# Will this change to a Trainium2 kernel pass its check?

The kernel runs 3 model parts in a row (falcon, hunyuan, whisper) on the 8 cores of one Trainium2 chip. It is written with Tile and Bass and kept as a source tree under src/, which a build step joins into one file. The check builds it, runs it in the instruction-level simulator with the race detector on, and compares the outputs with a reference. The source before the change passes.

## The change

~~~diff
--- a/src/common/consts.py
+++ b/src/common/consts.py
@@ -14,8 +14,8 @@
         def pick(out, step, compare, fill):
             nc.gpsimd.affine_select(out=out[:], in_=zero[:], pattern=[[step, 128]], compare_op=compare,
                                     fill=fill, base=0, channel_multiplier=-step)
-        pick(self.ident32, 1, ALU.not_equal, 1.0)
-        nc.vector.tensor_copy(self.ident[:], self.ident32[:])
+        pick(self.ident, 1, ALU.not_equal, 1.0)
         pick(self.upper, -1, ALU.is_ge, NEG)
         pick(self.lower, 1, ALU.is_ge, NEG)
+        pick(self.ident32, 1, ALU.not_equal, 1.0)
 
--- a/src/common/ffn.py
+++ b/src/common/ffn.py
@@ -59,7 +59,7 @@
         if us == SENT:
             return
         yield us
-def lagged(gens, lag):
+def lagged(gens, lag, before_last=None):
     waiting = []
     for gen in gens:
         yield from until_sent(gen)
@@ -67,5 +67,7 @@
         if len(waiting) > lag:
             yield from waiting.pop(0)
     for gen in waiting:
+        if before_last and gen is waiting[-1]:
+            before_last()
         yield from gen
 
--- a/src/falcon/ffn.py
+++ b/src/falcon/ffn.py
@@ -24,10 +24,7 @@
         return self.sums.run(pieces, m0, count, rows, close, *how, early=early)
     def first(self, *how):
         gens = [self.run(self.next, m0, count, slice(0, OWN2), *how, early=True) for m0, count in FIRST]
-        yield from lagged(gens[:-1], 1)
-        yield from until_sent(gens[-1])
-        self.env.fill(7.0)
-        yield from gens[-1]
+        yield from lagged(gens, 2, lambda: self.env.fill(7.0))
     def later(self, *how):
         gens = [self.run(self.next, m0, count, slice(0, OWN2), *how) for m0, count in LATER]
         gens += [self.run(self.rest, m0, 8, slice(OWN2, OWN2 + REST), *how) for m0 in (0, 8)]
--- a/src/falcon/stages.py
+++ b/src/falcon/stages.py
@@ -117,8 +117,7 @@
     def up(self, between):
         env = self.env
         for q, (h, hid) in enumerate(zip(self.alls, (self.hid_x[:, :, 0:256], self.hid_x[:, :, 256:512], self.hid_y, self.hid_b))):
-            if q == 3:
-                between()
+            between.get(q, lambda: None)()
             ffn.up(env, self.cols, h, hid, (0, 1, 2, 3))
         env.stream.done(*[f"f_wup{k}" for k in range(0, KD, 4)])
     def down_first(self, hand_over):
--- a/src/hunyuan/modulate.py
+++ b/src/hunyuan/modulate.py
@@ -36,21 +36,22 @@
     nc.gpsimd.dma_start(out=mine[:].unsqueeze(0), in_=out[:])
     env.exchange.gather(every[:], mine[:], "R e -> S (R e)", "side")
     return every
-def fetch(env, every, span, temp, bank):
+def fetch(env, every, span, temp):
+    raw = env.tile("h_mod_raw", [6 * KD, 128], F32, temp)
+    env.stream.small(raw[:], every[:].rearrange("(k p) -> k p", p=128))
+    gates = []
+    for j in (2, 5):
+        g = env.tile(f"h_gate{j}", [OWN, D], F32, span)
+        env.stream.small(g[:], every[D * j:D * j + D].unsqueeze(0).broadcast_to([OWN, D]))
+        gates.append(g)
+    return raw, gates
+def columns(env, raw, span, bank):
     nc = env.nc
-    raw = env.tile("h_mod_raw", [6 * KD, 128], F32, temp)
-    nc.gpsimd.dma_start(out=raw[:], in_=every[:].rearrange("(k p) -> k p", p=128))
     cols = env.tile("h_mod_col", [128, 6 * KD], F32, span)
     ps = env.bank("h_mod_turn", [128, 6 * KD], F32, bank)
     nc.tensor.transpose(ps[:], raw[:], env.consts.ident32[0:6 * KD, 0:6 * KD])
     nc.vector.tensor_copy(cols[:], ps[:])
     for j in (1, 4):
         nc.vector.tensor_scalar_add(cols[:, KD * j:KD * j + KD], cols[:, KD * j:KD * j + KD], 1.0)
-    gates = []
-    for j in (2, 5):
-        g = env.tile(f"h_gate{j}", [OWN, D], F32, span)
-        nc.gpsimd.dma_start(out=g[:], in_=every[D * j:D * j + D].unsqueeze(0).broadcast_to([OWN, D]))
-        gates.append(g)
-    part = {j: cols[:, KD * j:KD * j + KD] for j in range(6)}
-    return part, gates
+    return [cols[:, KD * j:KD * j + KD] for j in range(6)]
 
--- a/src/hunyuan/plan.py
+++ b/src/hunyuan/plan.py
@@ -1,6 +1,6 @@
 from src.common.stream import columns, rows, side_by_side
 from src.common.types import ALL
-from src.hunyuan.config import D, E, KD, KM, MH
+from src.hunyuan.config import D, KD, KM, MH
 SPEC = {
     "hunyuan_w_mod": (None, ALL), "hunyuan_b_mod": (ALL,),
     **{f"hunyuan_w_{n}": (None, ALL) for n in ("q", "k", "v", "ck", "cv", "up")},
@@ -14,8 +14,7 @@
     return [columns(f"h_wup{m}", ins["hunyuan_w_up"], 128 * m, 384, KD) for m in range(0, MH, 3)]
 def loads(ins):
     out = [side_by_side("h_wqkv", [ins[f"hunyuan_w_{n}"] for n in "qkv"], KD)]
-    out += [rows(f"h_wo{r}", ins["hunyuan_w_o"], 2 * E * r, 2, p=E) for r in range(8)]
-    out += [rows(f"h_w{n}{k}", ins[f"hunyuan_w_{n}"], 128 * k, 1) for n in ("cq", "co") for k in range(KD)]
+    out += [rows(f"h_w{n}{k}", ins[f"hunyuan_w_{n}"], 128 * k, 1) for n in ("o", "cq", "co") for k in range(KD)]
     out += up_loads(ins)[1:]
     out += [rows(f"h_wdn{m}", ins["hunyuan_w_down"], 128 * m, 2) for m in range(0, MH, 2)]
     assert KD * 128 == D
--- a/src/hunyuan/self_attn.py
+++ b/src/hunyuan/self_attn.py
@@ -5,9 +5,10 @@
 class SelfAttention:
     def __init__(self, env, q, k, v, span, exps):
         self.env, self.q, self.k, self.v = env, q, k, v
-        self.low, self.inv = ([env.tile(n, [128, TILES], F32, span) for _ in range(MINE)] for n in ("h_low", "h_inv"))
+        self.low = [env.tile("h_low", [128, TILES], F32, span) for _ in range(MINE)]
+        self.inv = [env.tile("h_inv", [OWN, 8], F32, span) for _ in range(MINE)]
         self.pad = [env.tile("h_pad", [128, TILES, M_ROW + 2], BF, span) for _ in range(MINE)]
-        self.rows = env.tile("h_rows", [128, TILES, MINE, E], BF, span)
+        self.rows = env.tile("h_rows", [OWN, 8, MINE, E], BF, span)
         self.p_at = [span.start for span in exps]
         for t in self.pad:
             env.nc.gpsimd.memset(t[:], 0.0)
@@ -35,14 +36,8 @@
             yield 0.4
         def sums():
             for c in range(2):
-                tiles = slice(3 * c, 3 * c + 3)
-                yield from weigh(env, lambda i: [(j, p[:, j, 128 * i:128 * i + 128]) for j in range(TILES)],
-                                 lambda j: v[:, j, head, 0:E + 1], tiles, E, self.rows[:, tiles, head, :], self.inv[head][:, tiles], out_banks[c])
+                owners = slice(4 * c, 4 * c + 4)
+                yield from weigh(env, lambda r: [(j, p[:, j, OWN * r:OWN * r + OWN]) for j in range(TILES)],
+                                 lambda j: v[:, j, head, 0:E + 1], owners, E, self.rows[:, owners, head, :], self.inv[head][:, owners], out_banks[c])
         self.pending = sums()
-    def turn(self, head, out, bank):
-        env, nc = self.env, self.env.nc
-        ps = env.bank("h_turn_ps", [128, T], BF, bank)
-        for i in range(TILES):
-            nc.tensor.transpose(ps[0:E, 128 * i:128 * i + 128], self.rows[:, i, head, :], env.consts.ident[:])
-        env.evac.copy(out, ps[0:E, :].rearrange("p (r t) -> p r t", t=OWN))
 
--- a/src/hunyuan/stages.py
+++ b/src/hunyuan/stages.py
@@ -6,7 +6,7 @@
 from src.common.owners import BLOCKS, MORE, NEXT, rows_in_order
 from src.common.turn import turn_all
 from src.common.types import ALU, BF, F32
-from src.common.vectors import Columns, add_row, row, rows_of
+from src.common.vectors import Columns, row, rows_of
 from src.hunyuan import cross, cross_kv, modulate, plan, qkv
 from src.hunyuan.config import (BLOCKS3, CHUNKS, D, E, EPS, HEADS, KD, M_ROW, MEM, MH, MINE, N4, OWN, ROOT, SCALE, T,
                                 TILES, V_W)
@@ -44,9 +44,13 @@
         self.finish_kv = yield from cross_kv.run(env, *self.text, self.gain["ckn"], self.k_all, self.v_all, temp, banks)
         every = yield from modulate.compute(env, silu, self.cond[1], span, banks)
         self.mod_at = every, keep.sub(keep.left), span
+    def send_before(self):
+        every, span, temp = self.mod_at
+        raw, self.gates = modulate.fetch(self.env, every, span, temp)
+        self.finish_kv()
+        self.mod_at = raw, span
     def modulation(self, bank):
-        self.finish_kv()
-        self.mod, self.gates = modulate.fetch(self.env, *self.mod_at, bank)
+        self.mod = modulate.columns(self.env, *self.mod_at, bank)
     def attention_input(self, x):
         env, ins, temp = self.env, self.env.ins, self.map.tail.again()
         self.x = x
@@ -63,8 +67,7 @@
         env, nc, span = self.env, self.env.nc, self.map.qkv.again()
         q, k = (env.tile(n, [128, MINE, T], BF, span) for n in ("h_q", "h_k"))
         v = env.tile("h_v", [128, TILES, MINE, V_W], BF, span)
-        self.mixes = [env.tile("h_mix", [E, 8, OWN], BF, span) for _ in range(MINE)]
-        self.all_mix = [env.tile("h_all_mix", [E, 8, OWN], BF, span) for _ in range(MINE)]
+        self.mix = env.tile("h_mix", [OWN, 8, MINE, E], BF, span)
         nc.gpsimd.memset(q[64:128, :, :], 0.0)
         nc.gpsimd.memset(k[64:128, :, :], 0.0)
         nc.gpsimd.memset(k[M_ROW:M_ROW + 2, :, :], 1.0)
@@ -72,26 +75,28 @@
         project = qkv.Project(env, self.h, self.rows[0], (self.gain["qn"], self.gain["kn"]), q, k, v, self.map.exps)
         ps = project.multiply(0, (0, 1, 2, 3), 4)
         for pair in range(qkv.PAIRS):
-            if pair == 0:
-                between()
             n = project.norm(pair, ps)
             if pair + 1 < qkv.PAIRS:
                 ps = project.multiply(pair + 1, (0, 1, 2, 3), 4)
             else:
                 env.stream.done("h_wqkv")
+                env.fill(3.0)
+            if pair == 0:
+                between()
+            else:
+                env.fill(2.0)
             project.turn(pair, n, (5, 6))
         self.att = SelfAttention(env, q, k, v, self.map.pads.again(), self.map.exps)
     def attention(self, whisper):
-        env, att, mixes, all_mix, span = self.env, self.att, self.mixes, self.all_mix, self.map.late_x.again()
+        env, nc, att, mix, span = self.env, self.env.nc, self.att, self.mix, self.map.late_x.again()
         self.x1, self.xb_at = env.tile("h_x1", [OWN, D], F32, span), span.take(D * 2)
         self.xb = env.tile("h_xb", [OWN, D], BF, self.xb_at)
         b_cq, b_co = (row(env, f"h_b{n}", env.ins[f"hunyuan_b_{n}"], span) for n in ("cq", "co"))
         self.late_rows = b_cq, b_co, row(env, "h_bdown", env.ins["hunyuan_b_down"], self.map.b_down.again())
         def close(head):
-            with env.exchange.open(all_mix[head][:]) as ex:
+            with env.exchange.open(mix[:, :, head, :]) as ex:
                 run(att.pending)
-                att.turn(head, mixes[head][:], 6)
-                ex.all_to_all(mixes[head][:])
+                ex.all_to_all(att.rows[:, :, head, :])
         run(att.row_max(0, (0, 2)))
         env.fill(1.5)
         att.max_rows(0, 6)
@@ -106,32 +111,22 @@
         whisper.make_room()
         whisper.fetch()
         env.filler.add(whisper.before((6, 7)))
-        self.project_mix(all_mix)
-    def project_mix(self, all_mix):
-        env, nc, x, gate = self.env, self.env.nc, self.x, self.gates[0]
-        temp = env.tile("h_gated", [OWN, D], F32, self.map.qkv.start)
-        ps = [env.bank("h_y_ps", [OWN, width], F32, b) for b, (_, width) in enumerate(BLOCKS3)]
-        def add(r, i, n, stop):
+        flat, mix_t = mix[:].rearrange("p r h e -> p (r h e)"), env.tile("h_mixt", [128, KD, OWN], BF, self.map.exps[1].start)
+        temp = env.tile("h_gated", [OWN, D], F32, self.map.exps[0].start)
+        for i, (k0, count) in enumerate(((0, 4), (4, 4), (8, 3))):
+            turn_all(env, mix_t[:, k0:k0 + count, :], flat[:, 128 * k0:], OWN, 128, count, (4 + i % 2,))
+        def take(n, ps):
             at, width = BLOCKS3[n]
-            nc.tensor.matmul(ps[n][:], all_mix[i][:, r, :], env.stream.take(f"h_wo{r}")[:, i, at:at + width], start=False, stop=stop)
-        for n, (at, width) in enumerate(BLOCKS3):
-            add_row(env, ps[n][:], self.rows[1][:, at:at + width], OWN)
-        for r in range(8):
-            for n in range(3):
-                add(r, 0, n, False)
-        for n, (at, width) in enumerate(BLOCKS3):
-            for r in range(8):
-                add(r, 1, n, r == 7)
             c = slice(at, at + width)
-            nc.vector.tensor_tensor(temp[:, c], ps[n][:], gate[:, c], ALU.mult)
-            nc.vector.tensor_tensor(self.xb[:, c], temp[:, c], x[:, c], ALU.add)
-            nc.gpsimd.tensor_tensor(self.x1[:, c], temp[:, c], x[:, c], ALU.add)
-        env.stream.done(*[f"h_wo{r}" for r in range(8)])
+            nc.vector.tensor_tensor(temp[:, c], ps, self.gates[0][:, c], ALU.mult)
+            nc.vector.tensor_tensor(self.xb[:, c], temp[:, c], self.x[:, c], ALU.add)
+            nc.gpsimd.tensor_tensor(self.x1[:, c], temp[:, c], self.x[:, c], ALU.add)
+        names = [f"h_wo{k}" for k in range(KD)]
+        cross.output(env, mix_t, lambda k: env.stream.take(names[k])[:, 0, :], self.rows[1], names, take, (0, 1, 2))
     def cross_attention(self):
         env, nc = self.env, self.env.nc
         span = self.map.cross.again()
         env.stream.side(self.w_up0, self.map.qkv.start)
-        env.fill(2.0)
         b_cq, b_co, self.b_down = self.late_rows
         x_t, mix_t = (env.tile(n, [128, KD, OWN], BF, span) for n in ("h_xt", "h_mixt"))
         q_t = env.tile("h_cq", [128, HEADS, OWN], BF, span)
--- a/src/schedule.py
+++ b/src/schedule.py
@@ -32,10 +32,10 @@
     env.filler.add(hunyuan.before(sbuf_map.hall.again(), (6, 7)))
     falcon.output()
     falcon.send()
-    def between():
+    def send_before():
         env.filler.finish()
-        hunyuan.modulation(6)
-    falcon.up(between)
+        hunyuan.send_before()
+    falcon.up({1: send_before, 3: lambda: hunyuan.modulation(6)})
     falcon.down_first(sbuf_map.hand.again())
     whisper.fetch_vectors()
     hunyuan.attention_input(falcon.y[0:OWN, 0:D])
~~~

## Review

The question is how the self-attention, the modulation and the mix tiles are placed in the first part of src/hunyuan/stages.py.

~~~text
$ cat -n src/hunyuan/stages.py | sed -n '1,80p'
1	from contextlib import contextmanager
2	from src.common.arena import Span
3	from src.common.ffn import until_sent
4	from src.common.norms import inv_sqrt, norm_turn, normalize
5	from src.common.order import merge, run
6	from src.common.owners import BLOCKS, MORE, NEXT, rows_in_order
7	from src.common.turn import turn_all
8	from src.common.types import ALU, BF, F32
9	from src.common.vectors import Columns, add_row, row, rows_of
10	from src.hunyuan import cross, cross_kv, modulate, plan, qkv
11	from src.hunyuan.config import (BLOCKS3, CHUNKS, D, E, EPS, HEADS, KD, M_ROW, MEM, MH, MINE, N4, OWN, ROOT, SCALE, T,
12	                                TILES, V_W)
13	from src.hunyuan.ffn import ALL_CHUNKS, Part
14	from src.hunyuan.self_attn import SelfAttention
15	class Hunyuan:
16	    def __init__(self, env, sbuf_map):
17	        self.env, self.map = env, sbuf_map
18	        keep = sbuf_map.keep.again()
19	        self.small = keep.sub(1024)
20	        self.keep = keep.sub(keep.left)
21	    def fetch(self, temp):
22	        env, ins = self.env, self.env.ins
23	        w_mod, w_ckv = plan.loads_before(ins)
24	        env.stream.side(w_ckv, temp)
25	        self.text = cross_kv.inputs(env, temp)
26	        self.cond = modulate.inputs(env, temp)
27	        self.w_up0 = plan.up_loads(ins)[0]
28	        self.vec = (Columns(env, "h_gain", [(n, ins[f"hunyuan_g_{n}"], E) for n in ("qn", "kn", "cqn", "ckn")], self.small),
29	                    Columns(env, "h_bup", [("b", ins["hunyuan_b_up"], 128)], self.small))
30	        env.stream.side(w_mod, self.keep.start)
31	    def before(self, temp, banks):
32	        env, keep = self.env, self.keep
33	        span = temp.sub(6 * 1024)
34	        temp = temp.sub(temp.left)
35	        self.k_all = env.tile("h_k_all", [E, 8, MINE, MEM], BF, keep)
36	        self.v_all = env.tile("h_v_all", [128, 8, 2, MINE, V_W], BF, keep)
37	        g = self.vec[0].turn(self.small, banks[0])
38	        for n in g:
39	            env.nc.vector.tensor_scalar_mul(g[n], g[n], ROOT * (SCALE if "q" in n else 1.0))
40	        self.gain = {n: v[0:E, :] for n, v in g.items()}
41	        self.b_up = self.vec[1].turn(self.small, banks[1])["b"]
42	        yield 0.1
43	        silu = modulate.condition(env, self.cond[0], span, banks[0])
44	        self.finish_kv = yield from cross_kv.run(env, *self.text, self.gain["ckn"], self.k_all, self.v_all, temp, banks)
45	        every = yield from modulate.compute(env, silu, self.cond[1], span, banks)
46	        self.mod_at = every, keep.sub(keep.left), span
47	    def modulation(self, bank):
48	        self.finish_kv()
49	        self.mod, self.gates = modulate.fetch(self.env, *self.mod_at, bank)
50	    def attention_input(self, x):
51	        env, ins, temp = self.env, self.env.ins, self.map.tail.again()
52	        self.x = x
53	        self.rows = rows_of(env, "h_bqkv", [ins[f"hunyuan_b_{n}"] for n in "qkv"], temp), row(env, "h_bo", ins["hunyuan_b_o"], temp)
54	        mine = env.tile("h_ht", [128, KD, OWN], BF, temp)
55	        self.h = env.tile("h_hall", [128, KD, T], BF, self.map.hall.start)
56	        @contextmanager
57	        def opened():
58	            with env.exchange.open(self.h[:].rearrange("p k (r t) -> p k r t", t=OWN)) as ex:
59	                yield lambda: ex.gather(mine[:], "R p k t -> S p k R t")
60	        norm_turn(env, mine, x, EPS, self.mod[1], self.mod[0], temp, "h_n1", (0, 1), 6.0, opened)
61	        env.stream.hold(self.h[:])
62	    def projections(self, between):
63	        env, nc, span = self.env, self.env.nc, self.map.qkv.again()
64	        q, k = (env.tile(n, [128, MINE, T], BF, span) for n in ("h_q", "h_k"))
65	        v = env.tile("h_v", [128, TILES, MINE, V_W], BF, span)
66	        self.mixes = [env.tile("h_mix", [E, 8, OWN], BF, span) for _ in range(MINE)]
67	        self.all_mix = [env.tile("h_all_mix", [E, 8, OWN], BF, span) for _ in range(MINE)]
68	        nc.gpsimd.memset(q[64:128, :, :], 0.0)
69	        nc.gpsimd.memset(k[64:128, :, :], 0.0)
70	        nc.gpsimd.memset(k[M_ROW:M_ROW + 2, :, :], 1.0)
71	        nc.gpsimd.memset(v[:, :, :, E:V_W], 1.0)
72	        project = qkv.Project(env, self.h, self.rows[0], (self.gain["qn"], self.gain["kn"]), q, k, v, self.map.exps)
73	        ps = project.multiply(0, (0, 1, 2, 3), 4)
74	        for pair in range(qkv.PAIRS):
75	            if pair == 0:
76	                between()
77	            n = project.norm(pair, ps)
78	            if pair + 1 < qkv.PAIRS:
79	                ps = project.multiply(pair + 1, (0, 1, 2, 3), 4)
80	            else:
~~~

The question is which spans the attention, the output projection and the cross attention use, and which tiles come after them.

~~~text
$ cat -n src/hunyuan/stages.py | sed -n '81,160p'
81	                env.stream.done("h_wqkv")
82	            project.turn(pair, n, (5, 6))
83	        self.att = SelfAttention(env, q, k, v, self.map.pads.again(), self.map.exps)
84	    def attention(self, whisper):
85	        env, att, mixes, all_mix, span = self.env, self.att, self.mixes, self.all_mix, self.map.late_x.again()
86	        self.x1, self.xb_at = env.tile("h_x1", [OWN, D], F32, span), span.take(D * 2)
87	        self.xb = env.tile("h_xb", [OWN, D], BF, self.xb_at)
88	        b_cq, b_co = (row(env, f"h_b{n}", env.ins[f"hunyuan_b_{n}"], span) for n in ("cq", "co"))
89	        self.late_rows = b_cq, b_co, row(env, "h_bdown", env.ins["hunyuan_b_down"], self.map.b_down.again())
90	        def close(head):
91	            with env.exchange.open(all_mix[head][:]) as ex:
92	                run(att.pending)
93	                att.turn(head, mixes[head][:], 6)
94	                ex.all_to_all(mixes[head][:])
95	        run(att.row_max(0, (0, 2)))
96	        env.fill(1.5)
97	        att.max_rows(0, 6)
98	        env.fill(1.0)
99	        merge(att.head(0, (2,), (4, 5)), att.row_max(1, (0,)), 1)
100	        att.max_rows(1, 6)
101	        close(0)
102	        run(att.head(1, (0, 2), (4, 5)))
103	        env.fill(0.5)
104	        close(1)
105	        env.filler.finish()
106	        whisper.make_room()
107	        whisper.fetch()
108	        env.filler.add(whisper.before((6, 7)))
109	        self.project_mix(all_mix)
110	    def project_mix(self, all_mix):
111	        env, nc, x, gate = self.env, self.env.nc, self.x, self.gates[0]
112	        temp = env.tile("h_gated", [OWN, D], F32, self.map.qkv.start)
113	        ps = [env.bank("h_y_ps", [OWN, width], F32, b) for b, (_, width) in enumerate(BLOCKS3)]
114	        def add(r, i, n, stop):
115	            at, width = BLOCKS3[n]
116	            nc.tensor.matmul(ps[n][:], all_mix[i][:, r, :], env.stream.take(f"h_wo{r}")[:, i, at:at + width], start=False, stop=stop)
117	        for n, (at, width) in enumerate(BLOCKS3):
118	            add_row(env, ps[n][:], self.rows[1][:, at:at + width], OWN)
119	        for r in range(8):
120	            for n in range(3):
121	                add(r, 0, n, False)
122	        for n, (at, width) in enumerate(BLOCKS3):
123	            for r in range(8):
124	                add(r, 1, n, r == 7)
125	            c = slice(at, at + width)
126	            nc.vector.tensor_tensor(temp[:, c], ps[n][:], gate[:, c], ALU.mult)
127	            nc.vector.tensor_tensor(self.xb[:, c], temp[:, c], x[:, c], ALU.add)
128	            nc.gpsimd.tensor_tensor(self.x1[:, c], temp[:, c], x[:, c], ALU.add)
129	        env.stream.done(*[f"h_wo{r}" for r in range(8)])
130	    def cross_attention(self):
131	        env, nc = self.env, self.env.nc
132	        span = self.map.cross.again()
133	        env.stream.side(self.w_up0, self.map.qkv.start)
134	        env.fill(2.0)
135	        b_cq, b_co, self.b_down = self.late_rows
136	        x_t, mix_t = (env.tile(n, [128, KD, OWN], BF, span) for n in ("h_xt", "h_mixt"))
137	        q_t = env.tile("h_cq", [128, HEADS, OWN], BF, span)
138	        mix = env.tile("h_cmix", [OWN, HEADS, E], BF, span)
139	        self.stats = env.tile("h_n3_st", [OWN, 3, 6], F32, span)
140	        temp = span.sub(15 * 1024)
141	        for k0, count in ((0, 4), (4, 4), (8, 3)):
142	            turn_all(env, x_t[:, k0:k0 + count, :], self.xb[:, 128 * k0:], OWN, 128, count, (4, 5))
143	        cross.queries(env, x_t, b_cq, self.gain["cqn"], q_t, temp.again(), (0, 1, 2, 3), (4, 5))
144	        att = cross.Attend(env, q_t, self.k_all, self.v_all, mix, temp.again())
145	        flat, done = mix[:].rearrange("p h e -> p (h e)"), 0
146	        att.scores(0, 0)
147	        for g in range(HEADS // 4):
148	            if g + 1 < HEADS // 4:
149	                att.scores(g + 1, 2 * ((g + 1) % 2))
150	            env.fill(1.5)
151	            att.sums(g, 4, 5)
152	            upto = (g + 1) * N4 // 128
153	            turn_all(env, mix_t[:, done:upto, :], flat[:, 128 * done:], OWN, 128, upto - done, (4,))
154	            done = upto
155	        def take(n, ps):
156	            at, width = BLOCKS3[n]
157	            c = slice(at, at + width)
158	            nc.vector.tensor_tensor(self.x1[:, c], ps, self.x1[:, c], ALU.add)
159	            nc.vector.bn_stats(self.stats[:, n, :], self.x1[:, c])
160	        names = [f"h_wco{k}" for k in range(KD)]
~~~

The byte map of SBUF decides which tiles share memory. The question is where qkv, exps, late_x, pads, tail, hall and keep lie, and how large each is.

~~~text
$ cat -n src/sbuf_map.py | sed -n '1,40p'
1	from src.common.arena import Span
2	from src.falcon.ffn import RECVS, SENDS, SLOT
3	TOTAL = 212736
4	CONST, RING, HAND, KEEP = 2560, 57 * 1024, 5632, 27 * 1024
5	SMALL, ATT = 10 * 1024, 25088
6	HALL = 16896
7	X1 = 8192
8	class SbufMap:
9	    def __init__(self):
10	        span = Span(0, TOTAL, "sbuf")
11	        self.const, self.ring = span.sub(CONST, "constants"), span.sub(RING, "ring")
12	        self.hand = span.sub(HAND, "hand-over")
13	        self.keep = span.sub(KEEP, "kept")
14	        self.work = work = span.sub(span.left, "work")
15	        w, rest = work.start, work.start + SMALL + ATT
16	        assert ATT == HALL + X1
17	        def at(start, size, name):
18	            assert start + size <= work.end, name
19	            return Span(start, size, name)
20	        self.hall = at(w + SMALL, HALL, "h of all tokens")
21	        self.late_x = at(rest, 16384, "x1, xb and rows")
22	        p0 = rest + 16384
23	        quarter = (SENDS + RECVS) * SLOT // 4
24	        self.exps = at(p0, quarter, "P of head 0"), at(p0 + 2 * quarter, quarter, "P of head 1")
25	        self.pads = at(p0 + quarter, quarter, "self attention")
26	        self.mem = at(p0 + 3 * quarter, quarter, "audio frames")
27	        self.qkv = at(p0 + 4 * quarter, 14592, "q, k, v and mix")
28	        self.b_down = at(self.qkv.end, 3072, "row of w_down")
29	        self.tail = at(work.end - 12288, 12288, "rows and first norm")
30	        self.cross = at(p0, 3 * quarter, "cross attention")
31	        assert self.b_down.end <= self.tail.start
32	        self.audio = at(w, SMALL + HALL - 2560, "cross keys and values")
33	        self.audio_w = at(w + SMALL + HALL, 8192, "w_ck"), at(work.end - 8192, 8192, "w_cv")
34	        self.frames_t = self.audio.end, self.qkv.start + 11008
35	        self.next = at(p0, 10752, "rows for the next layer")
36	        self.more = at(p0 + 10752, HALL, "the other rows, gathered")
37	        self.more_hid = at(self.audio.end, 2560 + 8192, "hidden of the other rows")
38	        self.small3 = at(self.keep.start, 8192 + 5760, "third layer's small tiles")
39	        self.rows3 = at(self.mem.start, quarter, "third layer's rows")
40	        self.temp3 = self.tail
~~~

In src/sbuf_map.py lines 24-30, the map puts exps, pads, mem, qkv and cross at p0 onward; cross covers exps and pads but not qkv. The qkv span holds 14592 bytes. The next question is what MINE, TILES, T, KD, V_W and E are, to total the qkv tiles.

~~~text
$ cat -n src/hunyuan/config.py | sed -n '1,16p'
1	from src.common.owners import OWN2
2	T, D, HID = 768, 1408, 6144
3	OWN, TILES = OWN2, 6
4	HEADS, E = 16, 88
5	MINE = 2
6	KD, MH = D // 128, HID // 8 // 128
7	MEM, MEM_D = 256, 1024
8	KM = MEM_D // 128
9	EPS = 1e-6
10	SCALE = 0.106600358
11	ROOT = float(E) ** 0.5
12	N4 = D // 4
13	BLOCKS3 = ((0, 512), (512, 512), (1024, 384))
14	CHUNKS = ((0, 3), (3, 3), (6, 3), (9, 2))
15	M_ROW = 96
16	V_W = E + 2
~~~

T is 768, TILES 6, MINE 2, E 88 and V_W 90. The next question is how large SENDS, RECVS and SLOT are, since (SENDS + RECVS) * SLOT // 4 bounds the pads and exps spans, and what first and run do.

~~~text
$ cat -n src/falcon/ffn.py | sed -n '1,43p'
1	from src.common import ffn
2	from src.common.ffn import lagged, until_sent
3	from src.common.owners import OWN2, REST
4	from src.common.types import ALU
5	from src.falcon.config import KD, MH, NEXT_M, PIECE
6	FIRST = ((0, 3), (3, 3), (6, 3), (9, 2))
7	LATER = ((NEXT_M, 3), (NEXT_M + 3, 2))
8	SLOT, SENDS, RECVS = 3 * OWN2 * 8 * 2, 4, 4
9	def up(env, cols, h, hid, banks):
10	    for m in range(MH):
11	        ffn.up(env, lambda k: env.stream.take(f"f_wup{k // 4 * 4}")[:, k % 4, 128 * m:128 * m + 128], KD, h, slice(0, 8), m, hid,
12	               cols["b_up"][:, m:m + 1], banks[m % len(banks)])
13	def piece(hid, at, q):
14	    return (hid, lambda send, j: send[:, :, j, at:at + PIECE * q].rearrange("p r (q t) -> p q r t", q=q),
15	            lambda ps: ps.rearrange("p (q r t) -> p q r t", q=q, t=PIECE))
16	class Down:
17	    def __init__(self, env, b_down, x1, y, hid_x, hid_y, hid_b, send_at, recv_at):
18	        self.env, self.x1, self.y = env, x1, y
19	        self.sums = ffn.Sums(env, lambda m, c: env.stream.take(f"f_wdn{m // 2 * 2}")[:, m % 2, c], MH, b_down, send_at, recv_at)
20	        self.next, self.rest = [piece(hid_x, 0, 2), piece(hid_y, 2 * PIECE, 1)], [piece(hid_b, 0, 1)]
21	    def run(self, pieces, m0, count, rows, *how, early=False):
22	        def close(ps, c):
23	            self.env.nc.vector.tensor_tensor(self.y[rows, c], ps, self.x1[rows, c], ALU.add)
24	        return self.sums.run(pieces, m0, count, rows, close, *how, early=early)
25	    def first(self, *how):
26	        gens = [self.run(self.next, m0, count, slice(0, OWN2), *how, early=True) for m0, count in FIRST]
27	        yield from lagged(gens[:-1], 1)
28	        yield from until_sent(gens[-1])
29	        self.env.fill(7.0)
30	        yield from gens[-1]
31	    def later(self, *how):
32	        gens = [self.run(self.next, m0, count, slice(0, OWN2), *how) for m0, count in LATER]
33	        gens += [self.run(self.rest, m0, 8, slice(OWN2, OWN2 + REST), *how) for m0 in (0, 8)]
34	        return Later(gens)
35	class Later:
36	    def __init__(self, gens):
37	        self.gens = gens
38	    def products(self):
39	        for gen in self.gens:
40	            yield from until_sent(gen)
41	    def sums(self, which):
42	        for gen in self.gens[which]:
43	            yield from gen
~~~

SLOT is 4608 bytes, so each quarter is 4 + 4 slots over 4, or 9216 bytes. The question now is how Sums, until_sent and lagged pair sends and receives in src/common/ffn.py, because the change holds two generators waiting.

~~~text
$ cat -n src/common/ffn.py | sed -n '1,70p'
1	from contextlib import nullcontext
2	from src.common.order import pe_us
3	from src.common.types import ACTF, BF, F32
4	from src.common.vectors import add_row
5	SENT = 0.0
6	def up(env, weight, kd, h, cores, m, hid, bias, bank):
7	    nc, t = env.nc, h.shape[3]
8	    n = cores.stop - cores.start
9	    ps = env.bank("up_ps", [128, n, t], F32, bank)
10	    for k in range(kd):
11	        nc.tensor.matmul(ps[:], weight(k), h[:, cores, k, :], start=k == 0, stop=k == kd - 1)
12	    nc.scalar.activation(hid[:, m, :], ps[:].rearrange("p r t -> p (r t)"), ACTF.Gelu_apprx_tanh, bias=bias)
13	    return pe_us(kd * n * t)
14	def down(env, weight, mh, hid, bank):
15	    ps = env.bank("dn_ps", [128, hid.shape[2]], F32, bank)
16	    for m in range(mh):
17	        env.nc.tensor.matmul(ps[:], weight(m), hid[:, m, :], start=m == 0, stop=m == mh - 1)
18	    return ps
19	def total(env, recv, bias, rows, bank):
20	    nc, count, n = env.nc, recv.shape[2], rows.stop - rows.start
21	    ps = env.bank("sum_ps", [128, 128 * count], F32, bank)
22	    add_row(env, ps[rows, :], bias, n)
23	    for j in range(count):
24	        for r in range(8):
25	            nc.tensor.matmul(ps[rows, 128 * j:128 * j + 128], recv[:, r, j, :], env.consts.ident[:],
26	                             start=False, stop=j == count - 1 and r == 7)
27	    return ps[rows, :]
28	class Sums:
29	    def __init__(self, env, weight, mh, bias, send_at, recv_at):
30	        self.env, self.weight, self.mh, self.bias = env, weight, mh, bias
31	        self.send_at, self.recv_at, self.n = send_at, recv_at, 0
32	    def run(self, pieces, m0, count, rows, close, banks, sum_banks, stream=None, early=False):
33	        env, t, n = self.env, rows.stop - rows.start, 0
34	        send = env.tile("send", [128, 8, count, t], BF, self.send_at[self.n % len(self.send_at)])
35	        recv = env.tile("recv", [128, 8, count, t], BF, self.recv_at[self.n % len(self.recv_at)])
36	        flat = "p r j t -> p r (j t)"
37	        to = recv[:].rearrange(flat)
38	        self.n += 1
39	        with env.exchange.open(to, stream=stream) if early else nullcontext() as ex:
40	            for j in range(count):
41	                c = slice(128 * (m0 + j), 128 * (m0 + j) + 128)
42	                for hid, place, view in pieces:
43	                    ps = down(env, lambda m: self.weight(m, c), self.mh, hid, banks[n % len(banks)])
44	                    n += 1
45	                    env.evac.copy(place(send, j), view(ps[:]))
46	                    yield pe_us(self.mh * hid.shape[2])
47	            if early:
48	                ex.all_to_all(send[:].rearrange(flat))
49	        if not early:
50	            env.exchange.all_to_all(to, send[:].rearrange(flat), stream=stream)
51	        yield SENT
52	        for j in range(0, count, 4):
53	            k = min(4, count - j)
54	            c = slice(128 * (m0 + j), 128 * (m0 + j + k))
55	            close(total(env, recv[:, :, j:j + k, :], self.bias[:, c], rows, sum_banks[(j // 4) % len(sum_banks)]), c)
56	            yield pe_us(8 * k * 128)
57	def until_sent(gen):
58	    for us in gen:
59	        if us == SENT:
60	            return
61	        yield us
62	def lagged(gens, lag):
63	    waiting = []
64	    for gen in gens:
65	        yield from until_sent(gen)
66	        waiting.append(gen)
67	        if len(waiting) > lag:
68	            yield from waiting.pop(0)
69	    for gen in waiting:
70	        yield from gen
~~~

The hazards are the overlap of mix with later tiles, two shared_outs in one tile, three pending receives and ring room. The question is what the deferred finish_kv call writes in cross_kv.py, because the change moves it behind the gate loads.

~~~text
$ cat -n src/hunyuan/cross_kv.py | sed -n '1,35p'
1	from src.common.norms import head_norm
2	from src.common.turn import turn_all
3	from src.common.types import BF, F32
4	from src.common.vectors import add_row, rows_of
5	from src.hunyuan.config import E, EPS, KM, MEM, MEM_D, MINE, V_W
6	def inputs(env, temp):
7	    mem = env.tile("h_mem", [128, 2, MEM_D], BF, temp)
8	    env.stream.load(mem[:], env.ins["hunyuan_mem"][:, :].rearrange("(j p) c -> p j c", p=128))
9	    return mem, rows_of(env, "h_bckv", [env.ins["hunyuan_b_ck"], env.ins["hunyuan_b_cv"]], temp)
10	def run(env, mem, bias, gain, k_all, v_all, temp, banks):
11	    nc = env.nc
12	    mem_t = env.tile("h_mem_t", [128, 2, KM, 128], BF, temp)
13	    k_mine = env.tile("h_k_mine", [E, MINE, MEM], BF, temp)
14	    v_mine = env.tile("h_v_mine", [128, 2, MINE, V_W], BF, temp)
15	    nc.vector.memset(v_mine[:], 1.0)
16	    w, norms = env.stream.take("h_wckv"), []
17	    for j in range(2):
18	        turn_all(env, mem_t[:, j, :, :], mem[:, j, :], 128, 128, KM, banks[j:j + 1])
19	        yield 0.6
20	    for j in range(2):
21	        ps = env.bank("h_ckv_ps", [128, 2 * MINE * E], F32, banks[j])
22	        add_row(env, ps[:], bias[:], 128)
23	        for k in range(KM):
24	            nc.tensor.matmul(ps[:], mem_t[:, j, k, :], w[:, k, :], start=False, stop=k == KM - 1)
25	        norms.append(env.tile("h_kn", [128, MINE, E], BF, temp))
26	        head_norm(env, norms[j][:], [ps[:, 0:MINE * E]], MINE, E, EPS, temp, "h_ck")
27	        env.evac.copy(v_mine[:, j, :, 0:E], ps[:, MINE * E:].rearrange("p (h e) -> p h e", h=MINE))
28	        yield 1.5
29	    def finish():
30	        for j, kn in enumerate(norms):
31	            turn_all(env, k_mine[:, :, 128 * j:128 * j + 128], kn[:].rearrange("p h e -> p (h e)"), 128, E, MINE, banks[j:j + 1], scale=gain)
32	        both = (k_all[:].rearrange("p r h t -> p r (h t)"), v_all[:].rearrange("p r j h e -> p r (j h e)"))
33	        mine = (k_mine[:].rearrange("p h t -> p (h t)"), v_mine[:].rearrange("p j h e -> p (j h e)"))
34	        env.exchange.run([(out, in_, {"repeat": "R p f -> S p R f"}) for out, in_ in zip(both, mine)], "side")
35	    return finish
~~~

The question is where the falcon stages place h, hid, send and recv while the raw tile now stays live.

~~~text
$ cat -n src/falcon/stages.py | sed -n '70,144p'
70	        self.gain, self.bias = spread(env, "f_gm", ins["falcon_g_m"], 128, span), spread(env, "f_bm", ins["falcon_b_m"], 128, span)
71	        self.b_o = row(env, "f_bo", ins["falcon_b_o"], plan.small)
72	        self.b_down = row(env, "f_bdn", ins["falcon_b_down"], plan.small)
73	        before_mix(Span(plan.rest.start + 48 * 1024, plan.rest.end - plan.rest.start - 48 * 1024))
74	        def close(head):
75	            run(att.pending)
76	            if head % 2:
77	                pair = head // 2
78	                with env.exchange.open(self.all_mix[:, pair, :, :]) as ex:
79	                    att.turn(rows[pair], mixes[pair][:], 7)
80	                    ex.all_to_all(mixes[pair][:])
81	        rows = [env.tile("f_rows", [128, TILES, 2 * E], BF, at) for at in att.rows_at]
82	        run(top.run(0, (0, 1, 2)))
83	        for head in range(HEADS):
84	            top.rows(head, 7)
85	            if head:
86	                close(head - 1)
87	            following = top.run(head + 1, (0, 1, 2)) if head + 1 < HEADS else iter(())
88	            merge(att.head(head, rows[head // 2], (3, 4), (5, 6)), following, 2)
89	        close(HEADS - 1)
90	        env.stream.hold(self.all_mix[:, 1, :, :])
91	    def output(self):
92	        env, plan = self.env, self.plan
93	        self.x1 = env.tile("f_x1", [128, D], F32, plan.att.end - D * 4)
94	        self.last_down = plan_loads(env.ins)[-1]
95	        self.norm = Norm2(env, self.own, self.x1, self.gain, self.bias, plan.small, plan.rest.start + 4096)
96	        mix.project(env, self.all_mix, self.b_o, self.norm, (0, 1, 2, 3))
97	        self.norm.finish()
98	        env.fill(6.0)
99	    def send(self):
100	        env = self.env
101	        span = self.plan.rest.again()
102	        self.hid_x = env.tile("f_hidx", [128, MH, 512], BF, span)
103	        self.hid_y = env.tile("f_hidy", [128, MH, 256], BF, span)
104	        self.hid_b = env.tile("f_hidb", [128, MH, 256], BF, span)
105	        self.slots = span.again_from()
106	        self.alls = [env.tile("f_h2all", [128, 8, KD, PIECE], BF, span) for _ in range(4)]
107	        mine = Span(self.plan.rest.start + 70912, 4096)
108	        self.norm.send(0, self.alls[0], mine, 4)
109	        env.stream.hold(self.alls[0][:])
110	        env.stream.done(*[f"f_wo1{r}" for r in range(8)], last=f"f_wup{KD - 4}")
111	        for q in range(1, 4):
112	            self.norm.send(q, self.alls[q], mine, 4 + q % 2)
113	        env.stream.hold(self.alls[3][:])
114	        env.stream.side(self.last_down, self.plan.rest.start + 62464)
115	        env.stream.pump()
116	        env.fill(8.0)
117	    def up(self, between):
118	        env = self.env
119	        for q, (h, hid) in enumerate(zip(self.alls, (self.hid_x[:, :, 0:256], self.hid_x[:, :, 256:512], self.hid_y, self.hid_b))):
120	            if q == 3:
121	                between()
122	            ffn.up(env, self.cols, h, hid, (0, 1, 2, 3))
123	        env.stream.done(*[f"f_wup{k}" for k in range(0, KD, 4)])
124	    def down_first(self, hand_over):
125	        env = self.env
126	        self.y = env.tile("f_y", [128, D], BF, hand_over)
127	        at = [self.slots.take(ffn.SLOT) for _ in range(ffn.SENDS + ffn.RECVS)]
128	        self.down = ffn.Down(env, self.b_down, self.x1, self.y, self.hid_x, self.hid_y, self.hid_b, at[:ffn.SENDS], at[ffn.SENDS:])
129	        first = self.down.first((0, 1, 2, 3), (4, 5))
130	        self.later = self.down.later((6, 7), (6, 7))
131	        env.filler.add(self.later.products())
132	        run(first)
133	    def sum_columns(self):
134	        self.env.stream.done(*[f"f_wdn{m}" for m in range(0, MH - 2, 2)])
135	        run(self.later.sums(slice(0, 2)))
136	    def close(self):
137	        env = self.env
138	        yield from self.later.sums(slice(2, 4))
139	        self.every = env.nc.dram_tensor("falcon_every", [8, 128, D], BF, addr_space="Shared")
140	        env.exchange.gather(self.every[:, :, :], self.y[:], "R p f -> S R p f", "late")
141	    def store(self):
142	        for block in BLOCKS:
143	            dst, src = rows_in_order(self.every, *block, D)(self.env.outs[0])
144	            self.env.nc.sync.dma_start(out=dst, in_=src)
~~~

The raw tile lies in the 6 KB part of hall. Kept tiles take 1024 + 8192 + 5760 + 11264 + 264 = 26504 of 27648 bytes, with k_all and v_all first. The question is where whisper.make_room, fetch and before write, since they come before the last reads of the mix tile in the changed attention.

~~~text
$ cat -n src/whisper/stages.py | sed -n '1,77p'
1	from src.common.arena import Span
2	from src.common.norms import norm_turn
3	from src.common.types import BF, F32
4	from src.common.vectors import Columns, row, rows_of
5	from src.whisper import cross, cross_kv, ffn, plan, self_attn, wide
6	from src.whisper.config import D, E, EPS, G, HALF, HEADS, K_AUG, KD, R_TILES, SCALE, T, V_W
7	class Whisper:
8	    def __init__(self, env, sbuf_map):
9	        self.env, self.map = env, sbuf_map
10	    def make_room(self):
11	        env = self.env
12	        self.keep = self.map.audio.again()
13	        self.k_t = env.tile("w_ck_t", [128, 2, HEADS, HALF], BF, self.keep)
14	        self.v = env.tile("w_cv", [128, R_TILES, HEADS, V_W], BF, self.keep)
15	    def fetch_vectors(self):
16	        env, ins, temp = self.env, self.env.ins, Span(self.map.hand.start + 4096, 1536)
17	        vec = [(n, ins[f"whisper_{n}"], 128) for n in ("g_a", "b_a", "g_c", "b_c", "g_m", "b_m")]
18	        cb = ins["whisper_b_ck"]
19	        self.vec = [Columns(env, "w_vec", vec, temp), Columns(env, "w_bck2", [("b", cb[0:256], 128)], temp),
20	                    Columns(env, "w_bck1", [("b", cb[256:G], 64)], temp)]
21	        self.b_cv = row(env, "w_bcv", ins["whisper_b_cv"], temp)
22	    def fetch(self):
23	        for load, span in zip(plan.loads_before(self.env.ins), self.map.audio_w):
24	            self.env.stream.side(load, span.start)
25	    def before(self, banks):
26	        env, mem = self.env, self.map.mem.start
27	        self.cols, two, one = (v.turn(self.keep, banks[0]) for v in self.vec)
28	        b_ck = env.tile("w_bck", [128, 3], F32, self.keep)
29	        env.nc.vector.tensor_copy(b_ck[:, 0:2], two["b"])
30	        env.nc.vector.tensor_copy(b_ck[:, 2:3], one["b"])
31	        yield from cross_kv.run(env, self.b_cv, b_ck[:], self.k_t, self.v, (mem, mem + 2560, mem + 5120), self.map.frames_t, banks)
32	    def run(self, x, y_at, quiet):
33	        env, ins, nc, cols = self.env, self.env.ins, self.env.nc, self.cols
34	        keep, span, temp = self.map.small3.again(), self.map.rows3.again(), self.map.temp3
35	        x1 = env.tile("w_x1", [T, D], F32, keep)
36	        b_cq, b_up, b_down = (row(env, f"w_b{n}", ins[f"whisper_b_{n}"], keep) for n in ("cq", "up", "down"))
37	        bias = rows_of(env, "w_bqkv", [ins[f"whisper_b_{n}"] for n in "qkv"], span)
38	        b_o, b_co = (row(env, f"w_b{n}", ins[f"whisper_b_{n}"], span) for n in ("o", "co"))
39	        q_t, k_t = (env.tile(n, [128, HEADS, T], BF, keep) for n in ("w_q", "w_k"))
40	        v = env.tile("w_v", [T, HEADS, V_W], BF, keep)
41	        mix = env.tile("w_mix", [T, HEADS, E], BF, keep)
42	        h = env.tile("w_h", [128, KD, T], BF, keep)
43	        nc.gpsimd.memset(v[:], 1.0)
44	        cross_kv.swap(env, self.k_t, self.v)
45	        norm_turn(env, h, x, EPS, cols["g_a"], cols["b_a"], temp.again(), "w_n", (4, 5), 6.0)
46	        ps = self_attn.project(env, h, env.stream.take("w_wqkv"), bias, 3, (0, 1, 2))
47	        env.stream.done("w_wqkv")
48	        t = temp.again()
49	        self_attn.to_rows(env, q_t, ps[0], SCALE, t, 3)
50	        self_attn.to_rows(env, k_t, ps[1], 1.0, t, 4)
51	        env.evac.copy(v[:, :, 0:E], ps[2][:].rearrange("p (h e) -> p h e", h=HEADS))
52	        env.fill(0.5)
53	        self_attn.attend(env, q_t, k_t, v, mix, t, (5, 3, 4))
54	        t = temp.again()
55	        every = wide.gather_mix(env, mix, t, 4)
56	        env.fill(5.0)
57	        wide.project(env, "o", every, b_o, x, x1, (0, 1, 2, 3))
58	        norm_turn(env, h, x1[:], EPS, cols["g_c"], cols["b_c"], temp.again(), "w_n", (4, 5), 6.0)
59	        t = temp.again()
60	        q_t = env.tile("w_cq", [128, HEADS, T], BF, t)
61	        ps = self_attn.project(env, h, env.stream.take("w_wcq"), b_cq, 1, (0,))
62	        env.stream.done("w_wcq")
63	        env.fill(1.0)
64	        self_attn.to_rows(env, q_t, ps[0], SCALE, t, 4)
65	        env.fill(1.0)
66	        quiet()
67	        cross.attend(env, q_t, self.k_t, self.v, mix, t, (0, 2), 4, (0, 1), 5)
68	        t = temp.again()
69	        every = wide.gather_mix(env, mix, t, 4)
70	        env.fill(5.0)
71	        wide.project(env, "co", every, b_co, x1, x1, (0, 1, 2, 3))
72	        norm_turn(env, h, x1[:], EPS, cols["g_m"], cols["b_m"], temp.again(), "w_n", (4, 5), 6.0)
73	        t = temp.again()
74	        y = env.tile("w_y", [T, D], BF, y_at)
75	        ffn.run(env, h, b_up, b_down, x1, y, t, (0, 1, 2, 3))
76	        env.nc.sync.dma_start(out=env.outs[2][:, :], in_=y[:])
77	        assert K_AUG == E + 2
~~~

whisper.before is added before the mix reads. The second buffer of frames_t starts at qkv.start + 11008, below the end of mix. The question is where falcon's plan.rest and slots lie.

~~~text
$ cat -n src/falcon/stages.py | sed -n '1,69p'
1	from src.common.arena import Span
2	from src.common.order import merge, run
3	from src.common.owners import BLOCKS, rows_in_order
4	from src.common.types import BF, F32
5	from src.common.vectors import Columns, row, spread
6	from src.falcon import ffn, mix, qkv
7	from src.falcon.alibi import constant_rows, position_rows
8	from src.falcon.attend import Attend
9	from src.falcon.config import D, E, HEADS, KD, MH, PIECE, T, TILES
10	from src.falcon.fold import Fold
11	from src.falcon.norm1 import Norm1
12	from src.falcon.norm2 import Norm2
13	from src.falcon.plan import Plan, ffn_loads as plan_loads
14	from src.falcon.scores import RowMax
15	from src.sbuf_map import ATT, SMALL
16	GROUPS = ((0, 1), (1, 1), (2, 2), (4, 2), (6, 2))
17	class Falcon:
18	    def __init__(self, env, sbuf_map):
19	        work = sbuf_map.work.again()
20	        self.env, self.plan = env, Plan(env, work.sub(SMALL, "falcon small"), work.sub(ATT, "falcon att"), work.sub(work.left, "falcon rest"))
21	    def projections(self):
22	        env, plan, ins = self.env, self.plan, self.env.ins
23	        span = plan.rest.again()
24	        n1 = Norm1(env, span)
25	        vec = [(n, ins[f"falcon_{n}"], 128) for n in ("g_a", "b_a", "b_q", "b_k", "b_up")]
26	        raw = Columns(env, "f_vec", vec, span)
27	        bv = row(env, "f_bv", ins["falcon_b_v"], plan.small)
28	        constant_rows(env, plan)
29	        cols = self.cols = raw.turn(plan.small, 7)
30	        xs = [n1.fetch(0)]
31	        env.stream.pump("f_wq1")
32	        xs.append(n1.fetch(1))
33	        env.stream.pump("f_wk1")
34	        xs.append(n1.fetch(2))
35	        env.stream.pump("f_wv1")
36	        xs += [n1.fetch(i) for i in range(3, 5)]
37	        fold = Fold(env, cols, bv, plan.small)
38	        parts = [[env.stream.take(f"f_w{w}{part}") for part in range(2)] for w in "qkv"]
39	        h_at = [span.take(KD * 256 * 2) for _ in range(2)]
40	        hs = []
41	        def turn(g):
42	            i0, n = GROUPS[g]
43	            hs.append(env.tile("f_h", [128, KD, 128 * n], BF, h_at[g % 2]))
44	            for i in range(i0, i0 + n):
45	                n1.run(i, xs[i], hs[g], 128 * (i - i0), (0, 1))
46	                if i + 5 < TILES:
47	                    xs.append(n1.fetch(i + 5))
48	                elif i + 5 == TILES:
49	                    env.stream.pump()
50	        fold.query_key(0, parts[0], 7, "act")
51	        turn(0)
52	        fold.query_key(1, parts[1], 7, "dve")
53	        turn(1)
54	        fold.value(parts[2], 7, "dve")
55	        for g, (i0, n) in enumerate(GROUPS):
56	            if 0 < g < len(GROUPS) - 1:
57	                turn(g + 1)
58	            last = qkv.project(env, plan, fold, hs[g], 128 * i0, 128 * n, (2, 3, 4, 5, 6))
59	            if g == 1:
60	                position_rows(env, plan, span.sub(15 * 1024), last)
61	        env.stream.done(*[f"f_w{w}{part}" for part in range(2) for w in "qkv"])
62	    def attention(self, before_mix):
63	        env, plan, ins = self.env, self.plan, self.env.ins
64	        span = plan.rest.again()
65	        self.all_mix = env.tile("f_all_mix", [128, 2, 8, 128], BF, span)
66	        mixes = [env.tile("f_mix", [128, 8, 128], BF, span) for _ in range(2)]
67	        top, att = RowMax(env, plan, span), Attend(env, plan, span)
68	        self.own = env.tile("f_own", [128, D], BF, span)
69	        mix.fetch_own(env, ins["falcon_x"], self.own)
~~~

plan.rest starts after SMALL and ATT, which is the same byte as rest in src/sbuf_map.py. The question is what MH, PIECE and D are for falcon, to place the slots after the three hid tiles.

~~~text
$ grep -rnE 'MH|PIECE =|^REST|OWN2|^T\b|^T,|REST =|HALF|NEXT_M =|def again_from|def take|def sub|def tile|def bank' src/falcon/config.py
1:T, D, HID = 1024, 2048, 8192
6:MH = HID // 8 // 128
7:PIECE = 32
10:NEXT_M = 11
~~~

MH is 8, so the hid tiles take 8192 + 4096 + 4096 = 16384 bytes and the falcon slots start at p0. Receive slots 0 and 1 then span p0 + 18432 to p0 + 27648, which is exps[1]. The question is what qkv.Project writes there, since norm(0) now precedes sum_columns.

~~~text
$ cat -n src/hunyuan/qkv.py | sed -n '1,39p'
1	from src.common.norms import head_norm
2	from src.common.turn import turn_all
3	from src.common.types import BF, F32
4	from src.common.vectors import add_row
5	from src.hunyuan.config import E, EPS, KD, MINE
6	QK = 2 * MINE * E
7	PAIRS = 3
8	class Project:
9	    def __init__(self, env, h, bias, gains, q, k, v, spans):
10	        self.env, self.h, self.bias, self.gains, self.q, self.k, self.v = env, h, bias, gains, q, k, v
11	        self.temps = spans
12	    def multiply(self, pair, banks, v_bank):
13	        env, nc, w = self.env, self.env.nc, self.env.stream.take("h_wqkv")
14	        out = []
15	        for i in range(2):
16	            tile = 2 * pair + i
17	            qk = env.bank("h_qk_ps", [128, QK], F32, banks[(2 * pair + i) % len(banks)])
18	            vp = env.bank("h_v_ps", [128, MINE * E], F32, v_bank)
19	            add_row(env, qk[:], self.bias[:, 0:QK], 128)
20	            add_row(env, vp[:], self.bias[:, QK:], 128)
21	            for k in range(KD):
22	                lhs = self.h[:, k, 128 * tile:128 * tile + 128]
23	                nc.tensor.matmul(qk[:], lhs, w[:, k, 0:QK], start=False, stop=k == KD - 1)
24	                nc.tensor.matmul(vp[:], lhs, w[:, k, QK:], start=False, stop=k == KD - 1)
25	            env.evac.copy(self.v[:, tile, :, 0:E], vp[:].rearrange("p (h e) -> p h e", h=MINE))
26	            out.append(qk[:])
27	        return out
28	    def norm(self, pair, qks):
29	        n = self.env.tile("h_qkn", [128, 4 * MINE, E], BF, self.temps[pair % 2].start)
30	        span = self.temps[pair % 2].again()
31	        span.take(4 * MINE * E * 2)
32	        head_norm(self.env, n[:], qks, 2 * MINE, E, EPS, span, "h_qk")
33	        return n
34	    def turn(self, pair, n, banks):
35	        for i in range(2):
36	            at = slice(128 * (2 * pair + i), 128 * (2 * pair + i) + 128)
37	            for j, (dst, gain) in enumerate(zip((self.q, self.k), self.gains)):
38	                h0 = 2 * MINE * i + MINE * j
39	                turn_all(self.env, dst[:, :, at], n[:, h0:h0 + MINE, :].rearrange("p h e -> p (h e)"), 128, E, MINE, banks[j:j + 1], scale=gain)
~~~

norm(0) writes exps[0], and norm(1), in exps[1], still follows the sums; that clobber is closed for the receives. A new hazard: head slices of mix are 2 * 88 = 176 bytes, so both heads meet inside one 352-byte row. Ring fit, fill on an empty filler and Tile's release order stay open, weighed as likely harmless.

## Verdict

1. The change sends self-attention rows untransposed into one mix tile, loads gates at q == 1, delays sum_columns, and lags falcon's sums by two.
2. sum_columns reads the receives in slots 0 and 1; the two slots span p0 + 18432 to p0 + 27648, which is exps[1]. norm(0) now runs first but writes exps[0]; norm(1), in exps[1], still follows.
3. exps[0] held send slots 0 and 1. The wait for those sends is likely Tile's own; not seen.
4. lagged reaches three pending receives over four slots. sum0 to sum2 precede fill(7.0), as before, so later generators meet the same free slots.
5. Mix ends over frames_t at qkv.start + 11008. The turns precede the first fill that can run whisper.before. Then h_mixt lies in exps[1] and h_gated in exps[0], after both heads' sums.
6. Most weight: the heads alternate every 176 bytes in mix, so two exchanges write neighbours. v_all already takes 8 peers' 720-byte parts; 720 and 176 are both 16 modulo 32, and that source passes. The block size and the order between the two exchanges stay open.
7. Kept tiles end at 26504 of 27648; raw stays in its 6 KB span; finish_kv uses banks 6 and 7, up uses 0 to 3.
8. h_wo row order equals (r h e). Each tile shrinks from 5632 to 2816 bytes, so ring room likely suffices; not computed. Outcome: passes.

Forecast: passes.

## The check

~~~text
tile_stack_falcon_hunyuan_whisper.py: 46 modules, 1926 lines
Relative error of output 0 in the simulator: 4.642e-03
Relative error of output 1 in the simulator: 5.012e-03
Relative error of output 2 in the simulator: 6.552e-03
1 passed
~~~

## What the pass rests on

The check passed with relative errors of 4.6e-3 to 6.6e-3. The order is that sum_columns reads receives 0 and 1 in exps[1] before norm(1) writes there. The question is what the docs say of a tile read after a newer tile has taken its bytes at the same offset.

~~~text
$ grep -rnE 'potentially conflicting|offset=|waiting for tile slot|released? (when|after|at|once)|last (use|access)|overlapping tile' docs
(library or docs, not printed)
~~~

The question is which lines of the changed projections hold the test on pair and the call of between.

~~~text
$ grep -rnE 'pair == 0|between\(|project\.norm|project\.turn|env\.fill\(' src/hunyuan/stages.py
78:            n = project.norm(pair, ps)
83:                env.fill(3.0)
84:            if pair == 0:
85:                between()
87:                env.fill(2.0)
88:            project.turn(pair, n, (5, 6))
101:        env.fill(1.5)
103:        env.fill(1.0)
108:        env.fill(0.5)
145:            env.fill(1.5)
168:        env.fill(5.0)
190:        env.fill(4.0)
195:        env.fill(4.0)
~~~

Lines 84-88 of the changed file hold the order, and `if pair == 0:` with its call stands once. The question is whether the first write waits for every use of an older tile.

~~~text
$ cat -n docs/trainium-docs/programming-models/02-tile.md | sed -n '46,66p'
(library or docs, not printed)
~~~

02-tile.md line 48 says of tiles placed with offset= that the first write to one is held back for the last use of those written before it on the same bytes; line 62 says that the compile stops at a single instruction whose input tile and output tile share bytes. The question is whether moving sum_columns behind turn(1) in the PE order closes a cycle through exps[1].

The safety rests on the PE order in projections: the sums of falcon's receives 0 and 1 are issued before turn(1). norm(1) writes in exps[1], on bytes of receive 0, and its first write waits for the last reads of that receive, the sum matmuls. With sum_columns behind turn(1), the transposes of turn(1) wait for norm(1), norm(1) waits for the sums, and the sums stand behind the transposes on PE, which manual_schedule keeps in program order. Tile's scheduler should find no instruction that can start.

~~~diff
--- a/src/hunyuan/stages.py
+++ b/src/hunyuan/stages.py
@@ -81,11 +81,11 @@
             else:
                 env.stream.done("h_wqkv")
                 env.fill(3.0)
-            if pair == 0:
-                between()
-            else:
+            if pair != 0:
                 env.fill(2.0)
             project.turn(pair, n, (5, 6))
+            if pair == 1:
+                between()
         self.att = SelfAttention(env, q, k, v, self.map.pads.again(), self.map.exps)
     def attention(self, whisper):
         env, nc, att, mix, span = self.env, self.env.nc, self.att, self.mix, self.map.late_x.again()
~~~

A deadlock at the build is likely: Tile's scheduler should stop on a tile slot in exps[1], likely a head_norm tile such as h_qk_sq or h_qkn, waiting for recv; the 8 cores should never run.

~~~text
tile_stack_falcon_hunyuan_whisper.py: 46 modules, 1926 lines
E   concourse.bass_interp.DeadlockException: Deadlock detected!
E   Tile h_qk_sq_3792 (needed by I-3795, InstActivation from src/common/norms.py:39) is waiting for a slot of tag 'offset=165760 bytes=2816 bufs=1 align_bytes=32' of pool 'sbuf' (bufs=1); live tiles on the bytes of that tag's free slots: recv_3258.
E   Tile w_wck_4401 (needed by I-4402, InstDMACopy from src/common/stream.py:44) is waiting for a slot of tag 'offset=121344 bytes=6400 bufs=1 align_bytes=32' of pool 'sbuf' (bufs=1); live tiles on the bytes of that tag's free slots: f_x1_1918.
E   If tiles on the same bytes must be live at the same time, give one of them other bytes, for example with offset= or a larger ring window.
Core 0 deadlocked waiting for tile slot h_qk_sq_3792 (space=SB, bytes=360448, tag=Some("offset=165760 bytes=2816 bufs=1 align_bytes=32_sbuf_95")) in I-3795
Core 0 deadlocked waiting for tile slot h_qk_sq_3792 (space=SB, bytes=360448, tag=Some("offset=165760 bytes=2816 bufs=1 align_bytes=32_sbuf_95")) in I-3796
Core 0 deadlocked waiting for tile slot w_wck_4401 (space=SB, bytes=819200, tag=Some("offset=121344 bytes=6400 bufs=1 align_bytes=32_sbuf_95")) in I-4402
(cores stuck: [0]; every core's waits and its program are in check.log)
1 failed
~~~

## Why

In src/hunyuan/stages.py the changed projections call sum_columns in pair 0, after norm(0) and multiply(1) but before turn(0). norm(0) writes in exps[0]; norm(1) writes in exps[1], where falcon's receives 0 and 1 lie, and comes after their sums. The changed kernel passed. The broken version called sum_columns after turn(1), which takes the output of norm(1), and Tile's scheduler stopped at the build: h_qk_sq, at offset 165760, waited for bytes on which recv was still live. This bears out the part of that order; the runs do not isolate the interleaved heads of h_mix, the earlier gate loads, the lag of two or the ring room. To carry away: the build failed with those sums behind turn(1), and held with them ahead of turn(0), in the source before the change and in the version that passed.

Read before the verdict: src/hunyuan/stages.py:1-80, src/hunyuan/stages.py:81-160, src/sbuf_map.py:1-40, src/hunyuan/config.py:1-16, src/falcon/ffn.py:1-43, src/common/ffn.py:1-70, src/hunyuan/cross_kv.py:1-35, src/falcon/stages.py:70-144, src/whisper/stages.py:1-77, src/falcon/stages.py:1-69, src/hunyuan/qkv.py:1-39.
